# Will this change to a Trainium2 kernel pass its check?

The kernel runs 3 model parts in a row (nomic, lumina, bloom560) on the 8 cores of one Trainium2 chip. It is written with Tile and Bass and kept as a source tree under src/, which a build step joins into one file. The check builds it, runs it in the instruction-level simulator with the race detector on, and compares the outputs with a reference. The source before the change passes.

## The change

~~~diff
--- a/src/bloom/attend.py
+++ b/src/bloom/attend.py
@@ -26,22 +26,31 @@
     k.stream.release(wv, done)
     yield
     k.t["b_vn"] = k.free[1] = act.do([done], nc.scalar.copy, k.at("b_vn")[:], acc)
-def softmax(k, scored):
-    nc, pe, dve, act = k.nc, k.pe, k.dve, k.act
-    s, sn = k.bank(2)[0:32, :], k.bank(0)[0:32, 0:1]
+def scores(k, scored):
+    nc, pe, dve = k.nc, k.pe, k.dve
+    turned, sn = k.bank(2)[:, 0:128].rearrange("p (j b h) -> p j b h", j=4, h=2), k.bank(0)[0:32, 0:1]
     pe.wait(k.t["b_q"], k.free[2], k.free[0])
     for b in range(16):
-        lhsT = k.at("b_qbd")[:, 32 * b : 32 * b + 32]
-        nc.tensor.matmul(s, lhsT, k.at("b_kT")[:, b, :, :], start=b == 0, stop=b == 15)
-        inst = nc.tensor.matmul(sn, lhsT, k.at("b_kn")[:, b : b + 1], start=b == 0, stop=b == 15)
-        if b in (5, 10):
+        for j in range(4):
+            nc.tensor.matmul(turned[:, j, b, :], k.at("b_kT")[:, b, j, :], k.at("b_qbd")[:, 34 * b : 34 * b + 2], start=True, stop=True)
+        inst = nc.tensor.matmul(sn, k.at("b_qbd")[:, 32 * b : 32 * b + 32], k.at("b_kn")[:, b : b + 1], start=b == 0, stop=b == 15)
+        if b == 7:
             yield
     done = pe.tick(inst)
     scored(done)
     yield
+    copied = dve.do([done], nc.vector.tensor_copy, k.at("b_sT")[:], k.bank(2)[:, 0:128])
+    yield
+    pe.wait(copied, k.t["b_ident"])
+    for j in range(4):
+        inst = nc.tensor.transpose(k.bank(2)[0:32, 128 * j : 128 * j + 128], k.at("b_sT")[:, 32 * j : 32 * j + 32], k.at("b_ident")[:])
+    k.t["b_s"] = pe.tick(inst)
+    yield
+def softmax(k):
+    nc, dve, act = k.nc, k.dve, k.act
     sc, pn = k.at("b_sc"), k.at("b_pn")
-    dve.do([done, k.t["b_bias"]], nc.vector.scalar_tensor_tensor, sc[:, 0:512], s, 0.125, k.at("b_bias")[:], MUL, ADD)
-    k.free[2] = k.free[0] = done = dve.do([], nc.vector.tensor_scalar, sc[:, 512:513], sn, 0.125, None, MUL)
+    dve.do([k.t["b_s"], k.t["b_bias"]], nc.vector.scalar_tensor_tensor, sc[:, 0:512], k.bank(2)[0:32, :], 0.125, k.at("b_bias")[:], MUL, ADD)
+    k.free[2] = k.free[0] = done = dve.do([], nc.vector.tensor_scalar, sc[:, 512:513], k.bank(0)[0:32, 0:1], 0.125, None, MUL)
     yield
     done = dve.do([done], nc.vector.tensor_reduce, k.at("b_negm")[:], sc[:], X, MAX, negate=True)
     done = act.do([done], nc.scalar.activation, sc[:], sc[:], EXP, bias=k.at("b_negm")[:], accum_out=k.at("b_sum")[:])
@@ -82,6 +91,7 @@
     yield
     yield from norm(k, k.at("b_x"), k.at("b_x"), ready, "g_a", "b_a")
     yield from project(k)
-    yield from softmax(k, scored)
+    yield from scores(k, scored)
+    yield from softmax(k)
     yield from mix(k)
 
--- a/src/bloom/plan.py
+++ b/src/bloom/plan.py
@@ -9,7 +9,7 @@
     return pack(
         at, ("b_bias", (32, 512), F32), ("b_qbd", (128, 512), BF), ("b_sel", (2, 32), BF), ("b_slope", (2, 1), BF), ("b_neg", (32, 1), F32), ("b_bv", (1, 128), BF),
         ("b_part0", f, BF), ("b_x16", f, BF), ("b_x", f, BF), ("b_c", f, F32), ("b_sq", f, BF), ("b_ln", (128, 16), F32), ("b_r", (128, 16), F32), ("b_t", f, F32),
-        ("b_hT", f, BF), ("b_hT2", (128, KB, 16, 2), BF), ("b_kn", (128, 16), BF), ("b_vn", (32, 128), BF), ("b_sc", (32, 513), F32),
+        ("b_hT", f, BF), ("b_hT2", (128, KB, 16, 2), BF), ("b_kn", (128, 16), BF), ("b_vn", (32, 128), BF), ("b_sT", (128, 128), F32), ("b_ident", (128, 128), F32), ("b_sc", (32, 513), F32),
         ("b_pn", (32, 513), BF), ("b_negm", (32, 1), F32), ("b_sum", (32, 1), F32), ("b_rec", (32, 1), F32), ("b_last", (32, 1), F32), ("b_diag", (32, 32), BF),
         ("b_pT", (128, 4, 32), BF), ("b_half", (128, 16), F32), ("b_mix", (128, 16), BF), ("b_x1", f, F32), ("b_xb", f, BF),
         ("b_pre", (128, 4, 16), F32), ("b_cube", (128, 4, 16), F32), ("b_tanh", (128, 4, 16), F32), ("b_hid", (128, 4, 16), BF), ("b_part", (128, 128), BF),
--- a/src/bloom/setup.py
+++ b/src/bloom/setup.py
@@ -9,6 +9,7 @@
     nc, pool, bias = k.nc, k.pool, k.at("b_bias")
     k.t["b_dist"] = pool.do([pool.now], nc.gpsimd.iota, bias[:].rearrange("p (j n) -> p j n", j=4), [[-1, 4], [-4, 128]], base=S, channel_multiplier=0, allow_small_or_imprecise_dtypes=True)
     k.t["b_zero"] = pool.do([pool.now], nc.gpsimd.memset, k.at("b_qbd")[:], 0.0)
+    k.t["b_ident"] = pool.do([pool.now], nc.gpsimd.tensor_copy, k.at("b_ident")[:], k.ident)
 def run(k, bank):
     nc, pe, dve = k.nc, k.pe, k.dve
     bias, sel, neg = k.at("b_bias"), k.at("b_sel"), k.at("b_neg")
~~~

## Review

Nothing has been printed yet besides the change itself, which adds b_sT and b_ident to a packed plan and a transposed score path. Which files make up src/, so that the sides of each hazard can be located?

~~~text
$ wc -l src/*
    1 src/NAME
   86 src/bloom/attend.py
   22 src/bloom/cache.py
   18 src/bloom/config.py
   55 src/bloom/ffn.py
   15 src/bloom/final.py
   16 src/bloom/first.py
   20 src/bloom/norm.py
   24 src/bloom/plan.py
   19 src/bloom/setup.py
  206 src/build.py
   33 src/common/arena.py
  104 src/common/attn.py
   34 src/common/consts.py
   29 src/common/core.py
   50 src/common/exchange.py
   25 src/common/heads.py
   27 src/common/lanes.py
   15 src/common/linear.py
    6 src/common/names.py
   58 src/common/norm.py
   53 src/common/plan.py
   15 src/common/rotary.py
   24 src/common/section.py
   81 src/common/stream.py
   38 src/common/swiglu.py
    6 src/common/warm.py
    8 src/lumina/attend.py
   21 src/lumina/config.py
  110 src/lumina/ffn.py
   44 src/lumina/fold.py
   21 src/lumina/inputs.py
   25 src/lumina/mod.py
   67 src/lumina/oproj.py
   51 src/lumina/plan.py
   70 src/lumina/qkv.py
   19 src/lumina/z.py
    8 src/main.py
   20 src/nomic/attend.py
   14 src/nomic/config.py
   41 src/nomic/ffn.py
   35 src/nomic/inputs.py
   35 src/nomic/oproj.py
   15 src/nomic/output.py
   24 src/nomic/plan.py
   81 src/nomic/qkv.py
  188 src/schedule.py
 1977 total
~~~

The change inserts two tiles of 128 by 128 F32 into the plan. How does src/bloom/plan.py place its tiles, and does a limit appear there?

~~~text
$ cat -n src/bloom/plan.py | sed -n '1,60p'
1	from src.bloom.config import KB
2	from src.common.arena import pack
3	from src.common.names import BF, F32
4	from src.common.stream import matrix
5	def persist(values, keys):
6	    return {**pack(values, ("b_vv", (128, 16, 2, 4, 64), BF)), **pack(keys, ("b_kT", (128, 16, 4, 128), BF))}
7	def work(at):
8	    f = (128, KB, 16)
9	    return pack(
10	        at, ("b_bias", (32, 512), F32), ("b_qbd", (128, 512), BF), ("b_sel", (2, 32), BF), ("b_slope", (2, 1), BF), ("b_neg", (32, 1), F32), ("b_bv", (1, 128), BF),
11	        ("b_part0", f, BF), ("b_x16", f, BF), ("b_x", f, BF), ("b_c", f, F32), ("b_sq", f, BF), ("b_ln", (128, 16), F32), ("b_r", (128, 16), F32), ("b_t", f, F32),
12	        ("b_hT", f, BF), ("b_hT2", (128, KB, 16, 2), BF), ("b_kn", (128, 16), BF), ("b_vn", (32, 128), BF), ("b_sc", (32, 513), F32),
13	        ("b_pn", (32, 513), BF), ("b_negm", (32, 1), F32), ("b_sum", (32, 1), F32), ("b_rec", (32, 1), F32), ("b_last", (32, 1), F32), ("b_diag", (32, 32), BF),
14	        ("b_pT", (128, 4, 32), BF), ("b_half", (128, 16), F32), ("b_mix", (128, 16), BF), ("b_x1", f, F32), ("b_xb", f, BF),
15	        ("b_pre", (128, 4, 16), F32), ("b_cube", (128, 4, 16), F32), ("b_tanh", (128, 4, 16), F32), ("b_hid", (128, 4, 16), BF), ("b_part", (128, 128), BF),
16	        ("b_total", f, F32), ("b_yT", f, BF), ("b_y2", (16, 1024), BF),
17	    )
18	def loads_keys(ins):
19	    keys = ins["bloom560_k_past"]
20	    return [("b_k", (128, 8, 256), [((0, 0), keys[b : b + 4].rearrange("b h (p j) e -> p (b h) (j e)", j=4))]) for b in range(0, 16, 4)]
21	def loads(ins):
22	    i = lambda n: ins["bloom560_" + n]
23	    qk = ("b_qk", (128, 8, 256), [(0, i("w_q")), (128, i("w_k"))])
24	    return [qk, ("b_v", (128, 8, 128), [(0, i("w_v"))])] + matrix("b_o", i("w_o"), 8, 256) + matrix("b_up", i("w_up"), 8, 256) + matrix("b_down", i("w_down"), 4, 512)
~~~

The change adds a pool copy of k.ident in src/bloom/setup.py. What surrounds that copy, and which waits does the setup use?

~~~text
$ cat -n src/bloom/setup.py | sed -n '1,60p'
1	from src.bloom.config import S
2	from src.common.lanes import Load
3	from src.common.names import MUL
4	def load(k):
5	    sem = Load(k.tc, "b_small")
6	    sem.tick(k.nc.sync.dma_start(k.at("b_slope")[:], k.ins["bloom560_slope"][:].unsqueeze(1)))
7	    k.t["b_small"] = sem.tick(k.nc.sync.dma_start(k.at("b_bv")[:], k.ins["bloom560_b_v"][:].unsqueeze(0)))
8	def constants(k):
9	    nc, pool, bias = k.nc, k.pool, k.at("b_bias")
10	    k.t["b_dist"] = pool.do([pool.now], nc.gpsimd.iota, bias[:].rearrange("p (j n) -> p j n", j=4), [[-1, 4], [-4, 128]], base=S, channel_multiplier=0, allow_small_or_imprecise_dtypes=True)
11	    k.t["b_zero"] = pool.do([pool.now], nc.gpsimd.memset, k.at("b_qbd")[:], 0.0)
12	def run(k, bank):
13	    nc, pe, dve = k.nc, k.pe, k.dve
14	    bias, sel, neg = k.at("b_bias"), k.at("b_sel"), k.at("b_neg")
15	    picked = dve.do([k.t["const"]], nc.vector.tensor_copy, sel[:].rearrange("p (b h) -> p b h", b=16), k.ident[0:2, 0:2].unsqueeze(1).to_broadcast([2, 16, 2]))
16	    ps = k.bank(bank)[0:32, 0:1]
17	    done = pe.do([picked, k.t["b_small"], k.free[bank]], nc.tensor.matmul, ps, sel[:], k.at("b_slope")[:], start=True, stop=True)
18	    k.free[bank] = done = dve.do([done], nc.vector.tensor_scalar, neg[:], ps, -1.0, None, MUL)
19	    k.t["b_bias"] = dve.do([done, k.t["b_dist"]], nc.vector.tensor_scalar, bias[:], bias[:], neg[:], None, MUL)
~~~

The plan packs its tiles from an offset, and the copy that the diff adds to setup waits on pool.now alone before it reads k.ident. Hazards to check are the shared arena bytes, the write of k.ident, banks 0 and 2 across a changed number of yields, and the start flag in bank 2. How does schedule.py place and interleave the steps?

~~~text
$ cat -n src/schedule.py | sed -n '1,75p'
1	from src.bloom import attend as b_attend
2	from src.bloom import cache, final, setup
3	from src.bloom import ffn as b_ffn
4	from src.common import consts, heads
5	from src.common.arena import SLAB
6	from src.common.core import Core
7	from src.common.exchange import Exchange
8	from src.common.names import BF
9	from src.common.plan import BEHIND_H2, BEHIND_OPROJ, BEHIND_SCORES, loads, whole
10	from src.common.section import section
11	from src.common.warm import warm
12	from src.lumina import attend as l_attend
13	from src.lumina import ffn as l_ffn
14	from src.lumina import fold, mod, z
15	from src.lumina import inputs as l_inputs
16	from src.lumina import oproj as l_oproj
17	from src.lumina import qkv as l_qkv
18	from src.lumina.config import PARTS
19	from src.nomic import attend, ffn, inputs, oproj, output, qkv
20	def nomic(k, ex):
21	    with section(k, "nomic_attention"):
22	        inputs.load_weights(k)
23	        inputs.load(k)
24	        consts.fill(k)
25	        consts.load(k)
26	        heads.fill(k)
27	        fold.fill(k)
28	        k.stream.feed()
29	        l_inputs.load(k)
30	        warm(k, 7, 10)
31	        attention = attend.attention(k)
32	        qkv.run(k, lambda: mod.silu(k, 6), lambda: (consts.table(k, 4), attention.start(0, 2)))
33	        attention.run()
34	    ex.send("n_mix", k.at("n_send")[:])
35	    with section(k, "modulation"):
36	        mod.product(k, 5)
37	    ex.send("mod", k.at("l_own")[:])
38	    with section(k, "nomic_tail", k.dve):
39	        k.nc.scalar.preload_act_table_set(k.EXP_LN)
40	        heads.clear_max(k)
41	        l_inputs.tables(k)
42	        warm(k, 7, 6)
43	        oproj.run(k)
44	        ffn.run(k)
45	        z.run(k)
46	    ex.send("zA", k.at("l_zA")[:].rearrange("p b c -> p (b c)"))
47	    with section(k, "nomic_rows"):
48	        fold.split_bias(k)
49	        output.run(k)
50	    ex.send("zB", k.at("l_zB")[:].rearrange("p b c -> p (b c)"))
51	    with section(k, "bloom_keys"):
52	        cache.keys(k, 0)
53	    store_own_y0(k)
54	def lumina(k, ex):
55	    with section(k, "lumina_attention", k.dve):
56	        attention = l_attend.attention(k)
57	        l_qkv.run(k, lambda: k.stream.go("b_qk", k.pe.now), attention)
58	        k.section.finish(k.pool, [k.at(n) for n in ("l_zsA", "l_zsB", "l_w")], k.pe.now)
59	        setup.load(k)
60	        setup.constants(k)
61	        cache.load_values(k)
62	        attention.run()
63	    ex.send_to_first("y0", k.at("n_y0")[:].rearrange("p h c -> p (h c)"), lambda: store_y0(k, ex))
64	    ex.next_group()
65	    ex.send("mixA", k.at("l_mixA")[:])
66	    ex.send("mixB", k.at("l_mixB")[:])
67	    with section(k, "lumina_oproj"):
68	        l_oproj.run(k)
69	    for q in range(len(PARTS)):
70	        with section(k, f"lumina_h{q}"):
71	            l_oproj.part(k, q)
72	        if q < 2:
73	            send_h(k, ex, q)
74	    ex.send("x16", k.at("b_x16")[:].rearrange("p b t -> p (b t)"))
75	    with section(k, "lumina_wait"):
~~~

The lines of plan.py import pack from src/common/arena.py and did not show its limit or its alignment. How does the arena turn a list of tiles into offsets?

~~~text
$ cat -n src/common/arena.py | sed -n '1,33p'
1	from src.common.names import BF, F32
2	SLAB = 212_736
3	BYTES = {BF: 2, F32: 4}
4	class Buffer:
5	    def __init__(self, at, shape, dtype):
6	        self.at, self.shape, self.dtype = at, shape, dtype
7	        n = BYTES[dtype]
8	        for s in shape[1:]:
9	            n *= s
10	        self.end = at + (n + 31) // 32 * 32
11	def pack(at, *rows):
12	    out = {}
13	    for name, shape, dtype in rows:
14	        out[name] = Buffer(at, list(shape), dtype)
15	        at = out[name].end
16	    assert at <= SLAB, f"{name} ends at {at}"
17	    return out
18	def end(plan):
19	    return max(b.end for b in plan.values())
20	class Arena:
21	    def __init__(self, nc, base, plan):
22	        self.nc, self.base, self.plan = nc, base, plan
23	        self.tensors = {}
24	        self.psum = [nc.alloc_psum_tensor(f"banks{i}", [128, 1024], F32) for i in range(0, 8, 2)]
25	        self.bank_free = [None] * 8
26	    def at(self, name):
27	        if name not in self.tensors:
28	            b = self.plan[name]
29	            self.tensors[name] = self.nc.alloc_sbuf_tensor_at(name, b.shape, b.dtype, offset=self.base + b.at)
30	        return self.tensors[name]
31	    def bank(self, i, dtype=F32, n=1):
32	        ap = self.psum[i // 2][:, i % 2 * 512 : (i % 2 + n) * 512]
33	        return ap if dtype == F32 else ap.bitcast(dtype)
~~~

The diff shows the new copy in bloom/setup.py reading k.ident behind pool.now and does not show which engine writes k.ident. Which engine writes it?

~~~text
$ cat -n src/common/consts.py | sed -n '1,34p'
1	from concourse import mybir
2	from src.common.lanes import Load
3	VECTORS = (
4	    ("lumina_cond", 12), ("nomic_g_a", 6), ("nomic_b_a", 6), ("nomic_g_m", 6), ("nomic_b_m", 6), ("lumina_b_mod", 9),
5	    ("bloom560_g_a", 8), ("bloom560_b_a", 8), ("bloom560_g_m", 8), ("bloom560_b_m", 8),
6	    ("bloom560_b_o", 8), ("bloom560_b_down", 8), ("bloom560_b_up", 4), ("bloom560_b_q", 1), ("bloom560_b_k", 1),
7	)
8	ROWS = sum(n for _, n in VECTORS)
9	FIRST = {name: (sum(n for _, n in VECTORS[:i]), n) for i, (name, n) in enumerate(VECTORS)}
10	def vec(k, name):
11	    first, n = FIRST[name]
12	    return k.at("table")[:, first : first + n]
13	def fill(k):
14	    nc, pool = k.nc, k.pool
15	    ident = k.at("ident")[:]
16	    zero = pool.tick(nc.gpsimd.memset(ident, 0.0))
17	    pool.tick(nc.gpsimd.memset(k.at("ones")[:], 1.0))
18	    for i, eps in enumerate((1e-5, 1e-6, -0.5)):
19	        pool.tick(nc.gpsimd.memset(k.at("eps")[:, i : i + 1], eps))
20	    pool.wait(zero)
21	    k.t["const"] = pool.tick(nc.gpsimd.affine_select(out=ident, in_=ident, compare_op=mybir.AluOpType.not_equal, fill=1.0, base=0, pattern=[[-1, 128]], channel_multiplier=1))
22	def load(k):
23	    sem, cond = Load(k.tc, "vectors"), Load(k.tc, "cond")
24	    for name, n in VECTORS:
25	        src, first = k.ins[name], FIRST[name][0]
26	        src = src[0, :] if len(src.shape) == 2 else src[:]
27	        lane = cond if name == "lumina_cond" else sem
28	        k.t["cond" if lane is cond else "rows"] = lane.tick(k.nc.gpsimd.dma_start(k.at("rows")[first : first + n, :], src.rearrange("(n p) -> n p", p=128)))
29	def table(k, bank):
30	    nc, pe, dve = k.nc, k.pe, k.dve
31	    ps = k.bank(bank, dtype=k.at("rows").dtype)[:, 0:ROWS]
32	    pe.wait(k.t["rows"], k.t["cond"], k.t["const"], k.free[bank])
33	    dve.wait(pe.tick(nc.tensor.transpose(ps, k.at("rows")[0:ROWS, :], k.ident[0:ROWS, 0:ROWS])))
34	    k.free[bank] = k.t["table"] = dve.tick(nc.vector.tensor_copy(k.at("table")[:, 0:ROWS], ps))
~~~

The lines of bloom/plan.py do not show the base offset that work receives. Where does src/common/plan.py place the arenas, and which of them overlap?

~~~text
$ cat -n src/common/plan.py | sed -n '1,53p'
1	from src.bloom import plan as bloom
2	from src.common.arena import SLAB, Buffer, end, pack
3	from src.common.names import BF, F32
4	from src.lumina import plan as lumina
5	from src.lumina.config import KB, PARTS
6	from src.nomic import plan as nomic
7	SLOTS, KEPT, ONCE, TURNED = 28, range(10, 21), range(4), range(4, 8)
8	BEHIND_OPROJ, BEHIND_SCORES, BEHIND_H2 = range(28, 29), range(29, 33), range(33, 34)
9	def whole():
10	    const = pack(0, ("ident", (128, 128), BF), ("ones", (128, 128), BF), ("rows", (128, 128), BF), ("table", (128, 128), F32), ("eps", (128, 3), F32))
11	    kept = lumina.persist(end(const))
12	    folded = lumina.folded(end(kept))
13	    received = {q: (128, 8, KB * n) for q, (_, n) in enumerate(PARTS)}
14	    over = pack(end(kept), ("l_sum0", received[0], BF), ("l_sum4", received[4], BF), ("l_rows0", (PARTS[0][1], 1536), BF))
15	    recv1 = pack(end(folded), ("l_zsA", (128, 8, 384), BF), ("l_zsB", (128, 8, 384), BF), ("n_recv", (96, 8, 160), BF))
16	    recv2 = pack(
17	        end(folded), *((n, (128, 8, 128), BF) for n in ("b_x16s", "b_px", "b_parts")), ("b_every", (128, 8, 16), BF), ("l_mixA", (128, 8, 128), BF), ("l_mixB", (128, 8, 64), BF),
18	        *((f"l_rows{q}", (PARTS[q][1], 1536), BF) for q in (2, 3)),
19	    )
20	    heads = pack(
21	        max(end(recv1), end(recv2)), ("qT", (128, 3, 1024), BF), ("kT", (128, 3, 1280), BF), ("v", (128, 10, 3, 65), BF),
22	        *((f"{n}{i}", s, t) for i in range(2) for n, s, t in (("part", (128, 4, 3), F32), ("negm", (128, 4), BF), ("recip", (128, 4), F32))),
23	    )
24	    ring = pack(SLAB - SLOTS * 4096, *((f"ring{i}", (128, 2048), BF) for i in range(SLOTS)))
25	    down = lumina.sums(ring["ring0"].at)
26	    first = nomic.work(end(heads))
27	    tabs = lumina.tables(end(first))
28	    second = lumina.work(heads["qT"].at, end(heads))
29	    low = bloom.persist(second["l_pT1"].end, ring[f"ring{TURNED.start}"].at)
30	    third = bloom.work(low["b_vv"].end)
31	    sum1 = pack(end(low), ("l_sum1", received[1], BF))
32	    h = pack(ring[f"ring{KEPT.stop}"].at, ("l_recvA", (128, 8, 128), BF), ("l_recvB", (128, 8, 64), BF), *((f"l_h2_{q}", shape, BF) for q, shape in received.items()))
33	    late_slots = {
34	        f"ring{i}": Buffer(at + 4096 * j, [128, 2048], BF)
35	        for at, slots in ((down["l_part1"].end, BEHIND_OPROJ), (low["b_kT"].at, BEHIND_SCORES), (h["l_h2_2"].at, BEHIND_H2))
36	        for j, i in enumerate(slots)
37	    }
38	    assert late_slots["ring28"].end == ring[f"ring{ONCE.stop - 1}"].end and end(second) <= low["b_vv"].end and end(third) <= ring["ring0"].at
39	    assert low["b_kT"].end == ring[f"ring{TURNED.stop - 1}"].end == late_slots["ring32"].end
40	    n_w = {"n_w": Buffer(folded["l_w"].at, [128, 3, 6, 192], BF)}
41	    rows = {f"l_rows{q}": Buffer({**over, **recv2}[n].at, [PARTS[q][1], 1536], BF) for q, n in ((1, "l_mixA"), (4, "l_rows0"))}
42	    late = {f"l_sum{q}": Buffer(h[n].at, list(received[q]), BF) for q, n in ((2, "l_h2_1"), (3, "l_recvA"))}
43	    assert late["l_sum3"].end <= h["l_h2_1"].at and late["l_sum2"].end <= h["l_h2_2"].at
44	    assert end(over) <= end(folded) and end(tabs) <= ring["ring0"].at and end(h) <= SLAB
45	    assert end(sum1) <= ring[f"ring{KEPT.start}"].at, f"{end(sum1)} past slot {KEPT.start} at {ring[f'ring{KEPT.start}'].at}"
46	    parts = [const, kept, folded, over, recv1, recv2, heads, first, tabs, second, down, low, third, sum1, ring, h, late, late_slots, n_w, rows]
47	    out = {name: b for part in parts for name, b in part.items()}
48	    assert sum(map(len, parts)) == len(out), "two buffers of one name"
49	    return out
50	def loads(ins):
51	    n_o, n_ffn = nomic.loads(ins)
52	    l_qkv, l_o, l_ffn = lumina.loads(ins)
53	    return lumina.loads_mod(ins) + n_o + n_ffn[:18] + l_qkv + n_ffn[18:] + bloom.loads_keys(ins), l_o + l_ffn + bloom.loads(ins), "b_k"
~~~

The plan shows third starts at the end of b_vv, must end by ring0, and is laid over the nomic work called first and the tables called tabs. The open hazard is that b_ident is written on pool over one of these while it is live. What tiles do the nomic plan's rows hold?

~~~text
$ cat -n src/nomic/plan.py | sed -n '1,24p'
1	from src.common.arena import end, pack
2	from src.common.names import BF, F32
3	from src.common.stream import matrix
4	from src.nomic.config import FB, KB, KT, OWN, QT
5	def work(at):
6	    keep = pack(at, ("n_own", (80, 2, 768), BF), ("n_ownT", (128, KB, OWN), BF))
7	    front = pack(
8	        end(keep), ("n_cos", (128, KT, 32), BF), ("n_sin", (128, KT, 2, 32), BF), ("n_sinr", (128, KT, 32), BF), *((f"n_{n}{i}", (128, 6, 64), BF) for i in range(2) for n in ("raw", "rb", "rot")),
9	        ("n_xT", (128, KB, KT * 128), BF), ("n_x0", (128, 5, 768), BF), ("n_x1", (128, 5, 768), BF),
10	    )
11	    attn = pack(end(keep), ("n_mix", (128, QT, 192), BF), ("n_send", (96, 8, OWN), BF), ("n_pT0", (128, KT, 384), BF), ("n_pT1", (128, KT, 384), BF))
12	    tail = pack(
13	        attn["n_pT0"].at, ("n_res", (128, KB, OWN), F32), ("n_ln", (128, OWN), F32), ("n_r", (128, OWN), F32), ("n_y0T", (128, KB, OWN), BF),
14	        ("n_c", (128, KB, OWN), F32), ("n_sq", (128, KB, OWN), BF), ("n_xb", (128, KB, OWN), BF),
15	        ("n_hid", (128, FB, OWN), BF), *((f"n_{n}{i}", (128, 3, OWN), F32) for i in range(2) for n in ("tanh", "silu")),
16	        ("n_y0", (80, 2, 768), BF),
17	    )
18	    return {**keep, **front, **attn, **tail}
19	def loads(ins):
20	    ffn = []
21	    for c in range(3):
22	        for n in ("gate", "up"):
23	            ffn += matrix(f"n_{n}", ins[f"nomic_w_{n}"][:, c * 1024 : c * 1024 + 1024], 2, 1024)
24	    return matrix("n_o", ins["nomic_w_o"], 8, 256, 96), ffn + matrix("n_down", ins["nomic_w_down"], 8, 256)
~~~

src/common/plan.py shows that persist, folded and work of the lumina plan enter the offset where third starts. Which shapes do these functions give, so that the offsets of b_sT and b_ident can be computed?

~~~text
$ cat -n src/lumina/plan.py | sed -n '1,51p'
1	from src.common.arena import pack
2	from src.common.names import BF, F32
3	from src.common.stream import matrix
4	from src.lumina.config import D, KB, KT, MOST, OWN, PARTS
5	def persist(at):
6	    return pack(
7	        at, ("l_cond", (128, 2, 12), F32), ("l_c12", (128, 12), BF), ("l_own", (128, 9), F32), ("l_mod", (128, 8, 9), F32), ("l_scale", (128, 2, 12), F32),
8	        ("l_shift", (128, 12), BF), ("l_xT", (128, 6, OWN), BF), ("l_ln", (128, OWN), F32), ("l_r", (128, OWN), F32),
9	    )
10	def folded(at):
11	    return pack(at, ("l_w", (128, 6, 576), BF), ("l_wt", (128, 576), F32), ("l_bias", (128, 576), BF), ("l_ones", (128, 128), BF))
12	def tables(at):
13	    return pack(at, ("l_cos", (128, KT, 32), BF), ("l_sin", (128, KT, 32), BF), ("l_gain", (128, 2, 64), BF), ("l_tabs", (128, 2, 2, KT, 64), BF))
14	def work(heads, at):
15	    front = pack(
16	        at, ("l_c6", (128, 6, OWN), F32), ("l_sq6", (128, 6, OWN), BF), ("l_zA", (128, 3, OWN), BF), ("l_zB", (128, 3, OWN), BF),
17	        *((f"l_{n}{i}", s, t) for i in range(2) for n, s, t in (
18	            ("raw", (128, 6, 64), BF), ("ra", (128, 6, 64), BF), ("rb", (128, 6, 64), BF),
19	            ("sqh", (128, 6, 64), BF), ("ss", (128, 6), F32), ("lnh", (128, 6), F32), ("rs", (128, 6), F32))),
20	        *((f"l_rot{i}", (128, 6, 64), BF) for i in range(3)),
21	    )
22	    attn = pack(at, ("l_pT0", (128, KT, 512), BF), ("l_pT1", (128, KT, 512), BF))
23	    tail = pack(
24	        heads, ("l_res", (128, KB, OWN), F32), *((f"l_h{q}", (128, KB, n), BF) for q, (_, n) in enumerate(PARTS)), ("l_c", (128, KB, OWN), F32),
25	        *((f"l_{n}{i}", (128, 256), F32) for i in range(2) for n in ("tanh", "silu")), *((f"l_hid{i}", (128, 4, 256), BF) for i in range(2)),
26	    )
27	    over = {**pack(tail["l_tanh0"].at, ("l_mT", (128, KB, OWN), BF), ("l_sq", (128, KB, OWN), BF)), **pack(tail["l_h0"].at, ("l_xb", (128, KB, OWN), BF))}
28	    assert tail["l_hid1"].end <= attn["l_pT1"].end and tail["l_res"].end <= at
29	    last = pack(tail["l_c"].at, *((f"l_{n}{i}", (128, KB, MOST), t) for n, t in (("y", F32), ("yT", BF)) for i in range(2)))
30	    sums = pack(tail["l_hid1"].end, ("l_s", (128, 4, KB * MOST), F32))
31	    return {**front, **attn, **tail, **over, **last, **sums}
32	def sums(at):
33	    return pack(at, *((f"l_part{i}", (128, 8 * KB * MOST), BF) for i in range(2)))
34	def loads_mod(ins):
35	    w = ins["lumina_w_mod"]
36	    return [("l_wmod", (128, 4, 384), [(0, w[u * 512 : u * 512 + 512, c * 384 : c * 384 + 384])]) for c in range(3) for u in range(3)]
37	def loads(ins):
38	    qkv = []
39	    for u in range(4):
40	        rows = slice(u * 384, u * 384 + 384)
41	        qkv.append(("l_qkv", (128, 3, 576), [(192 * i, ins[f"lumina_w_{n}"][rows, :]) for i, n in enumerate("kqv")]))
42	    ffn = [unit for n in ("gate", "up", "down") for unit in matrix(f"l_{n}", ins[f"lumina_w_{n}"], 4, 512)]
43	    return qkv, loads_o(ins["lumina_w_o"]), ffn
44	def loads_o(w):
45	    out = []
46	    for c in range(0, D, 512):
47	        for u in range(2):
48	            out.append(("l_o", (128, 4, 512), [((0, 0), w[768 * u : 768 * u + 768, c : c + 512].rearrange("(k q) c -> q k c", q=192)[0:128])]))
49	        pairs = w[:, c : c + 512].rearrange("(m two q) c -> two q m c", two=2, q=192)
50	        out.append(("l_o", (128, 4, 512), [((64 * two, 0), pairs[two, 128:192]) for two in range(2)]))
51	    return out
~~~

The lumina plan's shapes use KB, KT, MOST, OWN and PARTS, which src/lumina/plan.py imports without showing their values. What values do the capitalised names of the tree have?

~~~text
$ grep -rnE '^[A-Z][A-Z0-9_, ]* = ' src
src/bloom/config.py:1:ALL8 = ("core_a", "core_b", "hbm")
src/bloom/config.py:2:SHARDS = {
src/bloom/config.py:16:B, D, FF, S = 16, 1024, 4096, 512
src/bloom/config.py:17:KB = D // 128
src/bloom/config.py:18:EPS = 1e-5
src/common/arena.py:2:SLAB = 212_736
src/common/arena.py:3:BYTES = {BF: 2, F32: 4}
src/common/names.py:2:BF = mybir.dt.bfloat16
src/common/names.py:3:F32 = mybir.dt.float32
src/common/names.py:4:ADD, SUB, MUL, MAX, POW = (getattr(mybir.AluOpType, n) for n in ("add", "subtract", "mult", "max", "pow"))
src/common/names.py:5:X = mybir.AxisListType.X
src/common/names.py:6:EXP, LN, TANH, SQUARE, COPY, IDENT = (getattr(mybir.ActivationFunctionType, n) for n in ("Exp", "Ln", "Tanh", "Square", "Copy", "Identity"))
src/common/consts.py:3:VECTORS = (
src/common/consts.py:8:ROWS = sum(n for _, n in VECTORS)
src/common/consts.py:9:FIRST = {name: (sum(n for _, n in VECTORS[:i]), n) for i, (name, n) in enumerate(VECTORS)}
src/common/plan.py:7:SLOTS, KEPT, ONCE, TURNED = 28, range(10, 21), range(4), range(4, 8)
src/common/plan.py:8:BEHIND_OPROJ, BEHIND_SCORES, BEHIND_H2 = range(28, 29), range(29, 33), range(33, 34)
src/common/exchange.py:4:CORES = 8
src/common/exchange.py:5:ARMS = 256
src/common/exchange.py:6:ALL = [list(range(CORES))]
src/common/exchange.py:7:GATHER, SCATTER = ("R p c -> S p R c", "repeat"), ("R p s f -> s p R f", "rearrange")
src/common/exchange.py:8:FIRST = ("to core 0", None)
src/common/exchange.py:9:GROUPS = (
src/nomic/config.py:1:HEADS4 = ("core_b", "hbm")
src/nomic/config.py:2:SHARDS = {
src/nomic/config.py:7:T, D, FF = 1280, 768, 3072
src/nomic/config.py:8:KB = D // 128
src/nomic/config.py:9:FB = FF // 128
src/nomic/config.py:10:HEADS = 3
src/nomic/config.py:11:QT, KT = 5, 10
src/nomic/config.py:12:ITEMS = ((0, 0, 2), (0, 2, 5), (1, 0, 3), (1, 3, 5), (2, 0, 3), (2, 3, 4), (2, 4, 5))
src/nomic/config.py:13:OWN = 160
src/nomic/config.py:14:EPS = 1e-5
src/nomic/ffn.py:7:GROUP = 3
src/nomic/qkv.py:5:AHEAD = (1, 1, 2, 2, 3)
src/build.py:13:SRC = Path(__file__).resolve().parent
src/build.py:14:NAME = (SRC / "NAME").read_text().strip()
src/build.py:15:FUNCS = (ast.FunctionDef, ast.AsyncFunctionDef, ast.Lambda)
src/build.py:16:COMPS = (ast.ListComp, ast.SetComp, ast.DictComp, ast.GeneratorExp)
src/build.py:155:LOADED = {}
(57 lines in all)
~~~

The plans gave the shapes but not the Lumina constants; the grep for capitalised names printed 40 of its 57 lines, none of them from src/lumina/config.py. What are D, KB, KT, MOST, OWN and PARTS there?

~~~text
$ cat -n src/lumina/config.py | sed -n '1,21p'
1	ALL8 = ("core_a", "core_b", "hbm")
2	SHARDS = {
3	    "lumina_w_mod": (None, ALL8),
4	    "lumina_b_mod": (ALL8,),
5	    "lumina_w_q": (None, ALL8),
6	    "lumina_w_k": (None, ALL8),
7	    "lumina_w_v": (None, ALL8),
8	    "lumina_w_gate": (None, ALL8),
9	    "lumina_w_up": (None, ALL8),
10	    "lumina_w_down": (ALL8,),
11	}
12	T, D, FF = 1024, 1536, 4096
13	KB = D // 128
14	FB = 4
15	HEADS = 3
16	QT = KT = 8
17	ITEMS = ((0, 0, 1), (0, 1, 4), (0, 4, 8), (1, 0, 4), (1, 4, 8), (2, 0, 4), (2, 4, 6), (2, 6, 8))
18	OWN = 128
19	PARTS = ((0, 16), (16, 32), (48, 32), (80, 32), (112, 16))
20	MOST = max(n for _, n in PARTS)
21	EPS = 1e-6
~~~

Summed from the printed shapes, third starts at 81472 and b_ident spans 88672 to 89184, inside n_y0 at 88256 to 91328, which schedule.py line 63 sends after constants at line 60. How does src/common/exchange.py issue that send?

~~~text
$ cat -n src/common/exchange.py | sed -n '1,50p'
1	from contextlib import ExitStack
2	from concourse.libnrt import PhysicalAddress, get_dma_mask_from_physical, logical_to_physical_core_id
3	from concourse.mybir import EngineType
4	CORES = 8
5	ARMS = 256
6	ALL = [list(range(CORES))]
7	GATHER, SCATTER = ("R p c -> S p R c", "repeat"), ("R p s f -> s p R f", "rearrange")
8	FIRST = ("to core 0", None)
9	GROUPS = (
10	    {"mod": ("l_mod", GATHER), "n_mix": ("n_recv", SCATTER), "zA": ("l_zsA", GATHER), "zB": ("l_zsB", GATHER), "y0": ("y0_rows", FIRST)},
11	    {"mixA": ("l_recvA", SCATTER), "mixB": ("l_recvB", SCATTER), "x16": ("b_x16s", GATHER), **{f"h2_{q}": (f"l_h2_{q}", GATHER) for q in range(5)},
12	     "b_part0": ("b_px", GATHER), **{f"sum{q}": (f"l_sum{q}", SCATTER) for q in range(2)}},
13	    {"b_mix": ("b_every", GATHER), "b_parts": ("b_parts", GATHER), **{f"sum{q}": (f"l_sum{q}", SCATTER) for q in range(2, 5)},
14	     **{f"y1_{q}": (f"y1_rows{q}", FIRST) for q in range(5)}},
15	)
16	class Exchange:
17	    def __init__(self, k, dram):
18	        self.k, self.dram, self.stack, self.group = k, dram, ExitStack(), -1
19	    def next_group(self):
20	        self.stack.close()
21	        self.group += 1
22	        self.transfers = GROUPS[self.group]
23	        self.outs = {name: self.dram[buf][:, :] if buf in self.dram else self.k.at(buf)[:] for name, (buf, _) in self.transfers.items()}
24	        self.cc = self.stack.enter_context(self.k.tc.collective(replica_groups=ALL, shared_outs=list(self.outs.values()), sems=len(self.outs)))
25	    def send(self, name, src):
26	        pattern, form = self.transfers[name][1]
27	        out, sem = self._out_and_sem(name)
28	        inc = self.cc.remote_dma_broadcast_einops(out, src, remote_sem=sem, **{form: pattern})
29	        self.cc.wait_inc(sem, inc, acquire=[out])
30	    def send_to_first(self, name, src, store=None):
31	        (out, sem), n = self._out_and_sem(name), src.shape[0]
32	        for arm in self.k.tc.SwitchCoreId([EngineType.Pool, EngineType.SP], n=ARMS):
33	            rank = arm.logical % CORES
34	            if rank == 0:
35	                self.cc.wait_inc(sem, sum(_mask(arm, r).bit_count() for r in range(1, CORES)), acquire=[out])
36	                if store:
37	                    store()
38	            else:
39	                to = _address(arm, 0)
40	                self.cc.remote_dma(out[n * rank : n * rank + n, 0 : src.shape[1]], src, remote_sem=sem, pid=to.pnc, routing_id=to.rid, dma_engine_mask=_mask(arm, rank))
41	    def _out_and_sem(self, name):
42	        return self.outs[name], self.cc.sems[list(self.transfers).index(name)]
43	    def close(self):
44	        self.stack.close()
45	def _physical(arm, rank):
46	    return logical_to_physical_core_id(arm.logical - arm.logical % CORES + rank, int(arm) // 128)
47	def _address(arm, rank):
48	    return PhysicalAddress.from_phys(_physical(arm, rank))
49	def _mask(arm, rank):
50	    return get_dma_mask_from_physical(_physical(arm, rank), _physical(arm, 0))
~~~

The printed shapes settle the overlap of b_ident with n_y0. Whether it ends as a bad read or as wrong values stays a likelihood. Does the changed kernel fail on the send of n_y0?

## Verdict

1. The change inserts b_sT and b_ident before b_sc and writes b_ident on pool in bloom/setup.py constants.
2. Base: end(kept) 4480, folded adds 10624, recv2 adds 15616: heads start at 30720. Heads add 17984, giving 48704. Two l_pT tiles of 8192 and b_vv of 16384 put third at 81472. Tiles through b_vn add 6688: b_sT is 88160 to 88672 and b_ident is 88672 to 89184.
3. n_y0: 48704 + 4992 + 4480 puts n_pT0 at 58176. Tiles ahead of n_y0 add 30080, so n_y0 is 88256 to 91328. b_ident lies wholly inside it.
4. schedule.py line 60 runs constants before line 63 sends n_y0; exchange.py line 40 reads it on ranks other than 0. Before, the tile there was b_sc, which softmax writes after that send.
5. The send follows the write, and the order makes the send read b_ident's bytes. It likely ends as a bad read; otherwise values are wrong.
6. k.ident is written on pool, and the copy waits for pool.now: closed. l_tabs starts at 92864, past b_ident: closed.
7. Open: bank 2 start flags, banks across the changed yields, end of third, F32 transposes.

Forecast: bad read.

## The check

~~~text
tile_stack_nomic_lumina_bloom560.py: 45 modules, 1828 lines
E   concourse.bass_interp.WorkerFailure: Worker process crashed during simulation: 2 (exit code 1), 3 (exit code 1), 4 (exit code 1), 5 (exit code 1), 6 (exit code 1), 7 (exit code 1), 8 (exit code 1)
E   Worker 2 raised RuntimeError: Attempt to read data for sbuf tensor timed_kernel/n_y0_2537 (id: 104) accessed memory that's potentially conflicting with
E     - timed_kernel/b_ident_3198 (debug: Some(OpDebugInfo(OpDebugInfoData { op_name: None, tensorizer_id: None, filename: Some("tile_stack_nomic_lumina_bloom560.py"), lineno: Some(39), bass_funcname: Some("common_arena__Arena.at"), kernel_name: Some("test_tile_stack_nomic_lumina_bloom560:timed_kernel"), 
E    [len(self.mem_ids) = 217]
E   caused by RuntimeError: in instruction I-3957: OpDebugInfo(OpDebugInfoData { op_name: None, tensorizer_id: None, filename: Some("tile_stack_nomic_lumina_bloom560.py"), lineno: Some(471), bass_funcname: Some("common_exchange__Exchange.send_to_first"), kernel_name: Some("test_tile_stack_nomic_lumina_bloom560:timed_kernel"), 
E   (The other workers' errors are in this exception's `raised`, and on stderr.)
1 failed
~~~

## Finding the cause

The check answered yes: the send of n_y0 read bytes that b_ident had taken, on workers 2 to 8. One possible cure is to place b_ident off n_y0; the further hazards stay open. Which banks and waits does src/lumina/ffn.py use beside the bloom steps?

~~~text
$ cat -n src/lumina/ffn.py | sed -n '1,80p'
1	from src.bloom import first
2	from src.common.names import ADD, BF, MUL, TANH
3	from src.lumina.config import FB, KB, PARTS
4	from src.lumina.mod import mod
5	def take(k):
6	    k.t["l_ffn"] = {name: [k.stream.take(f"l_{name}") for _ in range(3)] for name in ("gate", "up", "down")}
7	def weights(k, name, b, f):
8	    units = k.t["l_ffn"][name]
9	    return units[f // 4][:, b, f % 4 * 128 : f % 4 * 128 + 128] if name == "down" else units[b // 4][:, b % 4, f * 128 : f * 128 + 128]
10	def part(k, q):
11	    size = 8 * KB * PARTS[q][1]
12	    return k.at(f"l_part{q % 2}")[:, 0:size].rearrange("p (r c) -> p r c", r=8)
13	def hidden(k, q, side):
14	    nc, pe, act, dve = k.nc, k.pe, k.act, k.dve
15	    x, hid = k.at(f"l_h2_{q}")[:].rearrange("p r (b j) -> p b r j", b=KB), k.at(f"l_hid{q % 2}")
16	    act_free, w = k.t.get(f"l_hid_free{q % 2}"), 8 * PARTS[q][1]
17	    for f in range(FB):
18	        i = f % 2
19	        banks, done = (4 + i, 6 + i), []
20	        tanh, silu = k.at(f"l_tanh{i}")[:, 0:w], k.at(f"l_silu{i}")[:, 0:w]
21	        for bank, name in zip(banks, ("gate", "up")):
22	            ps = k.bank(bank)[:, 0:w]
23	            pe.wait(k.free[bank])
24	            for b in range(KB):
25	                inst = nc.tensor.matmul(ps, weights(k, name, b, f), x[:, b], start=b == 0, stop=b == KB - 1)
26	            done.append(pe.tick(inst))
27	            if bank == banks[0]:
28	                t = act.do([done[0], k.t.get(f"l_tanh{i}")], nc.scalar.activation, tanh, ps, TANH, scale=0.5)
29	                s = k.free[bank] = k.t[f"l_tanh{i}"] = dve.do([t], nc.vector.scalar_tensor_tensor, silu, tanh, 1.0, ps, ADD, MUL)
30	            if f < FB - 1 and (w > 128 or bank == banks[1]):
31	                next(side, None)
32	        if (q, f) == (len(PARTS) - 1, FB - 1):
33	            for unit in k.t["l_ffn"]["gate"] + k.t["l_ffn"]["up"]:
34	                k.stream.release(unit, done[1])
35	        k.free[banks[1]] = k.t["l_hid"] = dve.do([s, done[1], act_free], nc.vector.scalar_tensor_tensor, hid[:, f, 0:w], silu, 0.5, ps, MUL, MUL)
36	    next(side, None)
37	def down(k, q, side):
38	    nc, pe, act = k.nc, k.pe, k.act
39	    n = PARTS[q][1]
40	    w, hid = 8 * n, k.at(f"l_hid{q % 2}")
41	    per, out = 512 // w, part(k, q).rearrange("p r (o j) -> p o r j", o=KB)
42	    pe.wait(k.t["l_hid"])
43	    for o in range(0, KB, per):
44	        left = (KB - o) // per - 1
45	        bank = 7 - left % 4
46	        pe.wait(k.free[bank])
47	        for i in range(per):
48	            for b in range(FB):
49	                inst = nc.tensor.matmul(k.bank(bank)[:, w * i : w * i + w], weights(k, "down", b, o + i), hid[:, b, 0:w], start=b == 0, stop=b == FB - 1)
50	        done = pe.tick(inst)
51	        src = k.bank(bank)[:, 0 : w * per].rearrange("p (o r j) -> p o r j", o=per, r=8)
52	        taken = first.part(k, o, per, src, done) if q == 0 and o < 8 else None
53	        k.free[bank] = copied = act.do([done, taken], nc.scalar.copy, out[:, o : o + per], src)
54	        if left == 2:
55	            k.section.finish(act, [k.arena.psum[2]], copied)
56	        next(side, None)
57	    k.t[f"l_hid_free{q % 2}"] = done
58	    k.section.finish(k.pool, [k.at(f"l_part{q % 2}")], copied)
59	def rows(k, q):
60	    nc, pe, act, dve = k.nc, k.pe, k.act, k.dve
61	    t0, n = PARTS[q]
62	    parts, s = k.at(f"l_sum{q}"), k.at("l_s")[:, :, 0 : KB * n]
63	    for i in range(4):
64	        dve.do([], nc.vector.tensor_tensor, s[:, i, :], parts[:, i, :], parts[:, i + 4, :], ADD)
65	        if i % 2:
66	            yield
67	    for i, m in ((0, 2), (1, 3), (0, 1)):
68	        done = dve.do([dve.now], nc.vector.tensor_tensor, s[:, i, :], s[:, i, :], s[:, m, :], ADD)
69	    yield
70	    ready = residual(k, q, slice(0, KB), s[:, 0, :], done)[1]
71	    for half in range(2):
72	        yield
73	        done = turn(k, q, half, 3, ready)
74	        lane, copy = (act, nc.scalar.copy) if half else (dve, nc.vector.tensor_copy)
75	        k.free[3] = lane.do([done], copy, k.at(f"l_rows{q}")[:, 768 * half : 768 * half + 768], k.bank(3, BF)[0:n, 0:768])
76	def last_rows(k, q):
77	    nc, pe, act, dve = k.nc, k.pe, k.act, k.dve
78	    n = PARTS[q][1]
79	    parts, w, sums, ready, done = k.at(f"l_sum{q}"), KB // 2 * n, [], [], []
80	    for half in range(2):
~~~

The check named the send at the joined file's line 471 as the reader and b_ident as the conflicting tensor. The full output may name further tensors. Which tensors and workers does check.log list?

~~~text
$ grep -rnE 'conflicting|timed_kernel/|caused by' check.log
33:RuntimeError: Attempt to read data for sbuf tensor timed_kernel/n_y0_2537 (id: 104) accessed memory that's potentially conflicting with
53:RuntimeError: Attempt to read data for sbuf tensor timed_kernel/n_y0_2537 (id: 104) accessed memory that's potentially conflicting with
73:RuntimeError: Attempt to read data for sbuf tensor timed_kernel/n_y0_2537 (id: 104) accessed memory that's potentially conflicting with
93:RuntimeError: Attempt to read data for sbuf tensor timed_kernel/n_y0_2537 (id: 104) accessed memory that's potentially conflicting with
113:RuntimeError: Attempt to read data for sbuf tensor timed_kernel/n_y0_2537 (id: 104) accessed memory that's potentially conflicting with
133:RuntimeError: Attempt to read data for sbuf tensor timed_kernel/n_y0_2537 (id: 104) accessed memory that's potentially conflicting with
153:RuntimeError: Attempt to read data for sbuf tensor timed_kernel/n_y0_2537 (id: 104) accessed memory that's potentially conflicting with
170:E   Worker 2 raised RuntimeError: Attempt to read data for sbuf tensor timed_kernel/n_y0_2537 (id: 104) accessed memory that's potentially conflicting with
171:E     - timed_kernel/b_ident_3198 (debug: Some(OpDebugInfo(OpDebugInfoData { op_name: None, tensorizer_id: None, filename: Some("tile_stack_nomic_lumina_bloom560.py"), lineno: Some(39), bass_funcname: Some("common_arena__Arena.at"), kernel_name: Some("test_tile_stack_nomic_lumina_
173:E   caused by RuntimeError: in instruction I-3957: OpDebugInfo(OpDebugInfoData { op_name: None, tensorizer_id: None, filename: Some("tile_stack_nomic_lumina_bloom560.py"), lineno: Some(471), bass_funcname: Some("common_exchange__Exchange.send_to_first"), kernel_name: Some("test_ti
~~~

The check named b_ident as the tensor over n_y0, so its new place must meet no live tile. The plan functions were read; where in src/ are further buffers or packs made that could lie between 96960 and 98048?

~~~text
$ grep -rnE 'pack\(|Buffer\(|alloc_sbuf|sbuf_tensor' src
src/bloom/plan.py:6:    return {**pack(values, ("b_vv", (128, 16, 2, 4, 64), BF)), **pack(keys, ("b_kT", (128, 16, 4, 128), BF))}
src/bloom/plan.py:9:    return pack(
src/schedule.py:179:    with nc.sbuf_tensor("slab", [128, SLAB // 2], BF), tc.manual_schedule():
src/common/arena.py:11:def pack(at, *rows):
src/common/arena.py:14:        out[name] = Buffer(at, list(shape), dtype)
src/common/arena.py:29:            self.tensors[name] = self.nc.alloc_sbuf_tensor_at(name, b.shape, b.dtype, offset=self.base + b.at)
src/common/plan.py:10:    const = pack(0, ("ident", (128, 128), BF), ("ones", (128, 128), BF), ("rows", (128, 128), BF), ("table", (128, 128), F32), ("eps", (128, 3), F32))
src/common/plan.py:14:    over = pack(end(kept), ("l_sum0", received[0], BF), ("l_sum4", received[4], BF), ("l_rows0", (PARTS[0][1], 1536), BF))
src/common/plan.py:15:    recv1 = pack(end(folded), ("l_zsA", (128, 8, 384), BF), ("l_zsB", (128, 8, 384), BF), ("n_recv", (96, 8, 160), BF))
src/common/plan.py:16:    recv2 = pack(
src/common/plan.py:20:    heads = pack(
src/common/plan.py:24:    ring = pack(SLAB - SLOTS * 4096, *((f"ring{i}", (128, 2048), BF) for i in range(SLOTS)))
src/common/plan.py:31:    sum1 = pack(end(low), ("l_sum1", received[1], BF))
src/common/plan.py:32:    h = pack(ring[f"ring{KEPT.stop}"].at, ("l_recvA", (128, 8, 128), BF), ("l_recvB", (128, 8, 64), BF), *((f"l_h2_{q}", shape, BF) for q, shape in received.items()))
src/common/plan.py:34:        f"ring{i}": Buffer(at + 4096 * j, [128, 2048], BF)
src/common/plan.py:40:    n_w = {"n_w": Buffer(folded["l_w"].at, [128, 3, 6, 192], BF)}
src/common/plan.py:41:    rows = {f"l_rows{q}": Buffer({**over, **recv2}[n].at, [PARTS[q][1], 1536], BF) for q, n in ((1, "l_mixA"), (4, "l_rows0"))}
src/common/plan.py:42:    late = {f"l_sum{q}": Buffer(h[n].at, list(received[q]), BF) for q, n in ((2, "l_h2_1"), (3, "l_recvA"))}
src/nomic/plan.py:6:    keep = pack(at, ("n_own", (80, 2, 768), BF), ("n_ownT", (128, KB, OWN), BF))
src/nomic/plan.py:7:    front = pack(
src/nomic/plan.py:11:    attn = pack(end(keep), ("n_mix", (128, QT, 192), BF), ("n_send", (96, 8, OWN), BF), ("n_pT0", (128, KT, 384), BF), ("n_pT1", (128, KT, 384), BF))
src/nomic/plan.py:12:    tail = pack(
src/nomic/attend.py:6:    finish = lambda item, mixed: pack(k, range(*item[1:]), mixed) if item[0] == HEADS - 1 else None
src/nomic/attend.py:8:def pack(k, tiles, ready):
src/lumina/plan.py:6:    return pack(
src/lumina/plan.py:11:    return pack(at, ("l_w", (128, 6, 576), BF), ("l_wt", (128, 576), F32), ("l_bias", (128, 576), BF), ("l_ones", (128, 128), BF))
src/lumina/plan.py:13:    return pack(at, ("l_cos", (128, KT, 32), BF), ("l_sin", (128, KT, 32), BF), ("l_gain", (128, 2, 64), BF), ("l_tabs", (128, 2, 2, KT, 64), BF))
src/lumina/plan.py:15:    front = pack(
src/lumina/plan.py:22:    attn = pack(at, ("l_pT0", (128, KT, 512), BF), ("l_pT1", (128, KT, 512), BF))
src/lumina/plan.py:23:    tail = pack(
src/lumina/plan.py:27:    over = {**pack(tail["l_tanh0"].at, ("l_mT", (128, KB, OWN), BF), ("l_sq", (128, KB, OWN), BF)), **pack(tail["l_h0"].at, ("l_xb", (128, KB, OWN), BF))}
src/lumina/plan.py:29:    last = pack(tail["l_c"].at, *((f"l_{n}{i}", (128, KB, MOST), t) for n, t in (("y", F32), ("yT", BF)) for i in range(2)))
src/lumina/plan.py:30:    sums = pack(tail["l_hid1"].end, ("l_s", (128, 4, KB * MOST), F32))
src/lumina/plan.py:33:    return pack(at, *((f"l_part{i}", (128, 8 * KB * MOST), BF) for i in range(2)))
~~~

The lists of pack and Buffer lines gave no further SBUF plan beyond those read, and rows uses bank 3 and hidden and down banks 4 to 7, apart from banks 0 and 2. The lines listed from check.log name n_y0 in each failed read and b_ident as the conflicting tensor of worker 2. Does placing b_ident last in third, past tabs, cure it?

The message names n_y0 read in send_to_first while its bytes were last written through b_ident, on workers 2 to 8, the ranks that take the remote_dma arm at exchange.py line 40. The changed line of bloom/plan.py puts b_ident right behind b_sT, at 88672 to 89184, inside n_y0 at 88256 to 91328. The added copy in setup.constants writes it at schedule.py line 60, before the send of n_y0 at line 63. At the end of work, b_y2 ends at 96576 + 512 = 97088, where 96576 is its end without both tiles and 512 is b_sT, so b_ident takes 97088 to 97600. That lies past tabs, which ends at 96960, and before ring0 at 98048. b_sT stays: scores writes it after the send.

~~~diff
--- a/src/bloom/plan.py
+++ b/src/bloom/plan.py
@@ -9,11 +9,11 @@
     return pack(
         at, ("b_bias", (32, 512), F32), ("b_qbd", (128, 512), BF), ("b_sel", (2, 32), BF), ("b_slope", (2, 1), BF), ("b_neg", (32, 1), F32), ("b_bv", (1, 128), BF),
         ("b_part0", f, BF), ("b_x16", f, BF), ("b_x", f, BF), ("b_c", f, F32), ("b_sq", f, BF), ("b_ln", (128, 16), F32), ("b_r", (128, 16), F32), ("b_t", f, F32),
-        ("b_hT", f, BF), ("b_hT2", (128, KB, 16, 2), BF), ("b_kn", (128, 16), BF), ("b_vn", (32, 128), BF), ("b_sT", (128, 128), F32), ("b_ident", (128, 128), F32), ("b_sc", (32, 513), F32),
+        ("b_hT", f, BF), ("b_hT2", (128, KB, 16, 2), BF), ("b_kn", (128, 16), BF), ("b_vn", (32, 128), BF), ("b_sT", (128, 128), F32), ("b_sc", (32, 513), F32),
         ("b_pn", (32, 513), BF), ("b_negm", (32, 1), F32), ("b_sum", (32, 1), F32), ("b_rec", (32, 1), F32), ("b_last", (32, 1), F32), ("b_diag", (32, 32), BF),
         ("b_pT", (128, 4, 32), BF), ("b_half", (128, 16), F32), ("b_mix", (128, 16), BF), ("b_x1", f, F32), ("b_xb", f, BF),
         ("b_pre", (128, 4, 16), F32), ("b_cube", (128, 4, 16), F32), ("b_tanh", (128, 4, 16), F32), ("b_hid", (128, 4, 16), BF), ("b_part", (128, 128), BF),
-        ("b_total", f, F32), ("b_yT", f, BF), ("b_y2", (16, 1024), BF),
+        ("b_total", f, F32), ("b_yT", f, BF), ("b_y2", (16, 1024), BF), ("b_ident", (128, 128), F32),
     )
 def loads_keys(ins):
     keys = ins["bloom560_k_past"]
~~~

The check likely passes: b_ident at 97088 to 97600 meets no earlier tile of the plan, so the send reads n_y0 as output.py wrote it. What remains unproved is the new score path itself, its start flags in bank 2 and its F32 transposes, which no run has reached.

~~~text
tile_stack_nomic_lumina_bloom560.py: 45 modules, 1828 lines
Relative error of output 0 in the simulator: 3.199e-03
Relative error of output 1 in the simulator: 3.838e-03
Relative error of output 2 in the simulator: 6.015e-03
1 passed
~~~

The fix was run again with one part left out at a time (lines of the changed kernel):
- src/bloom/plan.py:12: needed; without it: E   AssertionError
- src/bloom/plan.py:16: needed; without it: E   KeyError: 'b_ident'

## Why

In src/bloom/plan.py the change put b_ident at 88672 to 89184, inside n_y0 at 88256 to 91328. setup.constants, at schedule.py line 60, wrote b_ident before send_to_first, at line 63, read n_y0. Worker 2's message names n_y0 as the tensor read and b_ident as the conflict, in send_to_first; workers 2 to 8 crashed. With b_ident last in work, at 97088 to 97600, the run passed; that patch also moved b_sc through b_y2 down by 512 bytes, but the message names b_ident.

In these runs, a bloom tile that constants wrote ahead of the send of n_y0 failed where it lay on n_y0's bytes and held where it lay off them, while tiles on those bytes that the bloom attention steps wrote after that send, such as b_sc, held.

Read before the verdict: src/bloom/plan.py:1-60, src/bloom/setup.py:1-60, src/schedule.py:1-75, src/common/arena.py:1-33, src/common/consts.py:1-34, src/common/plan.py:1-53, src/nomic/plan.py:1-24, src/lumina/plan.py:1-51, src/lumina/config.py:1-21, src/common/exchange.py:1-50.
